# Will this change to a Trainium2 kernel pass its check?

The kernel runs 3 model parts in a row (nomic, lumina, bloom560) on the 8 cores of one Trainium2 chip. It is written with Tile and Bass and kept as a source tree under src/, which a build step joins into one file. The check builds it, runs it in the instruction-level simulator with the race detector on, and compares the outputs with a reference. The source before the change passes.

## The change

~~~diff
--- a/src/bloom/attention.py
+++ b/src/bloom/attention.py
@@ -7,7 +7,7 @@
 def prepare(core):
     t, v = core.t, core.nc.vector
     core.dve.by(v.memset(t["b_Q"][:, :, :], 0.0))
-    core.dve.by(v.memset(t["b_qk"][:, :], 0.0))
+    core.dve.by(v.memset(t["b_qk"][:, :, :, :], 0.0))
     core.dve.by(v.memset(t["b_one"][:, :], 1.0))
     core.dve.by(v.memset(t["b_ones"][:, :], 1.0))
 def loads(core):
@@ -15,16 +15,16 @@
     key = 4 * np.arange(128)[None, :] + np.arange(4)[:, None]
     table = core.nc.inline_tensor((PAST - key).reshape(1, PAST).astype(np.float32))
     after = core.now()
-    core.stream.load("b_alibi", t["b_alibi"][:, :], table[:, :].to_broadcast([32, PAST]), after)
-    for h in range(2):
-        src = core.ins["bloom560_slope"][h:h + 1].unsqueeze(0).to_broadcast([B, 1])
-        core.stream.load("b_slope", t["b_slope"][B * h:B * (h + 1), 0:1], src, after)
+    core.stream.load("b_alibi", t["b_alibi"][:, :], table[:, :].to_broadcast([128, PAST]), after)
+    core.stream.load("b_slope", t["b_slope"][:, :], core.ins["bloom560_slope"].unsqueeze(0).to_broadcast([128, 2]), after)
 def bias(core):
-    t, v = core.t, core.nc.vector
+    t, v, heads = core.t, core.nc.vector, core.c["spread_f32"]
     core.stream.need(v, "b_alibi", "b_slope")
-    stat = t["b_stat"]
-    core.dve.by(v.tensor_scalar_mul(stat[:, SLOPE:SLOPE + 1], t["b_slope"][:, 0:1], -1.0)).wait(v)
-    core.dve.by(v.tensor_scalar_mul(t["b_alibi"][:, :], t["b_alibi"][:, :], stat[:, SLOPE:SLOPE + 1]))
+    slope = t["b_stat"][:, SLOPE:SLOPE + 1]
+    core.dve.by(v.tensor_mul(slope, t["b_slope"][:, 0:1], heads[:, 0:1])).wait(v)
+    core.dve.by(v.scalar_tensor_tensor(slope, t["b_slope"][:, 1:2], heads[:, 64:65], slope, core.alu.mult, core.alu.add)).wait(v)
+    core.dve.by(v.tensor_scalar_mul(slope, slope, -1.0)).wait(v)
+    core.dve.by(v.tensor_scalar_mul(t["b_alibi"][:, :], t["b_alibi"][:, :], slope))
 def scores(core):
     t, v, pe = core.t, core.nc.vector, core.nc.tensor
     core.dve.mark().wait(v)
@@ -33,15 +33,18 @@
     for h in range(2):
         rows = slice(64 * h, 64 * (h + 1))
         core.dve.by(v.tensor_copy(flat[rows, B * h:B * h + 33 * (B - 1) + 1:33], q[rows, :]))
-        ready = core.dve.by(v.tensor_mul(t["b_qk"][rows, B * h:B * (h + 1)], q[rows, :], k[rows, :]))
+        four = lambda view: view[rows, :].unsqueeze(1).to_broadcast([64, 4, B])
+        ready = core.dve.by(v.tensor_mul(t["b_qk"][rows, :, h, :], four(q), four(k)))
     bank, small = core.side.next(), core.side.next()
-    ps = bank.take(pe)[0:32, :]
+    ps = bank.take(pe)
     ready.wait(pe)
     for m in core.kt_ready:
         m.wait(pe)
-    accumulate(core, ps, [(t["b_Q"][:, b, :], t["b_KT"][:, b, :]) for b in range(B)])
-    new = small.take(pe)[0:32, 0:1]
-    done = core.pe.by(accumulate(core, new, [(t["b_qk"][:, :], t["b_one"][:, :])]))
+    for i in range(4):
+        for c in range(4):
+            accumulate(core, ps[32 * c:32 * (c + 1), :], [(t["b_Q"][:, 4 * c + i, :], t["b_KT"][:, 4 * c + i, :])], start=i == 0, stop=i == 3)
+    new = small.take(pe)[:, 0:1]
+    done = core.pe.by(accumulate(core, new, [(t["b_qk"][:, :, :, :].rearrange("p c h b -> p (c h b)"), t["b_one"][:, :])]))
     yield
     stat, sc = t["b_stat"], t["b_scores"]
     done.wait(v)
@@ -56,12 +59,12 @@
     core.dve.by(v.reciprocal(stat[:, INV:INV + 1], stat[:, SUM:SUM + 1])).wait(v)
     core.dve.by(v.tensor_mul(stat[:, NEW:NEW + 1], t["b_P"][:, PAST:PAST + 1], stat[:, INV:INV + 1])).wait(v)
     for i, col in enumerate((INV, NEW)):
-        core.dve.by(v.tensor_scalar_mul(t["b_diag"][:, i, :], core.c["stack16_f32"][0:32, :], stat[:, col:col + 1]))
+        core.dve.by(v.tensor_scalar_mul(t["b_diag"][:, i, :], core.c["pick_f32"], stat[:, col:col + 1]))
     core.p_ready = done
 def mix(core):
     t, v, pe = core.t, core.nc.vector, core.nc.tensor
     bank = core.side.next()
-    ps = half_words(bank.take(pe))[:, 0:128].rearrange("p (j r) -> p j r", r=32)
+    ps = half_words(bank.take(pe))[:, 0:512].rearrange("p (j r) -> p j r", r=128)
     core.p_ready.wait(pe)
     done = core.pe.by(transposes(core, [(ps[:, j, :], t["b_P"][:, 128 * j:128 * (j + 1)]) for j in range(4)]))
     yield
@@ -73,12 +76,13 @@
     core.stream.need(pe, "b_V")
     turned.wait(pe)
     spread = ps[:, 64:64 + 2 * B]
-    accumulate(core, spread, [(core.c["spread_f32"][0:32, :], t["b_diag"][:, :, :].rearrange("p i b -> p (i b)"))])
+    accumulate(core, spread, [(core.c["spread_f32"], t["b_diag"][:, :, :].rearrange("p i b -> p (i b)"))])
     for part in range(4):
         for b in range(4 * part, 4 * part + 4):
             for h in range(2):
+                row = 32 * (b // 4) + B * h + b
                 accumulate(core, ps[64 * h:64 * (h + 1), b:b + 1],
-                           [(t["b_V"][:, b, h, 64 * j:64 * (j + 1)], t["b_PT"][:, j, B * h + b:B * h + b + 1]) for j in range(4)])
+                           [(t["b_V"][:, b, h, 64 * j:64 * (j + 1)], t["b_PT"][:, j, row:row + 1]) for j in range(4)])
         done = core.pe.by(core.last_matmul)
         yield
     done.wait(v)
--- a/src/bloom/out.py
+++ b/src/bloom/out.py
@@ -1,3 +1,4 @@
+from src.common.glu import two_halves
 from src.common.mm import accumulate
 from src.bloom.config import B, D, FT, KD
 from src.bloom.norm import norm
@@ -32,17 +33,11 @@
     bank.give(mark)
     core.hid_ready = core.on_act(t["b_hid"][:, :, :], t["b_pre"][:, :, :], "Gelu_apprx_tanh", (mark,))
 def parts(core, exchange):
-    t, v, pe = core.t, core.nc.vector, core.nc.tensor
+    t, pe = core.t, core.nc.tensor
     core.stream.need(pe, "b_wd")
     core.hid_ready.wait(pe)
-    for j in range(2):
-        cols = slice(512 * j, 512 * (j + 1))
-        bank = core.side.next()
-        ps = bank.take(pe)[0:B, :]
-        done = core.pe.by(accumulate(core, ps, [(t["b_hid"][:, m, :], t["b_wd"][:, m, cols]) for m in range(FT)]))
-        done.wait(v)
-        mark = core.dve.by(v.tensor_copy(t["b_part"][:, cols], ps))
-        bank.give(mark)
+    mark = two_halves(core, core.side.next(), B, [t["b_hid"][:, m, :] for m in range(FT)],
+                      lambda cols: [t["b_wd"][:, m, cols] for m in range(FT)], t["b_part"])
     return exchange.post("b_parts", lambda r: [(to, t["b_parts"][B * r:B * (r + 1), :], t["b_part"][:, :]) for to in range(8)], [mark])
 def total(core, came):
     t, v, pe = core.t, core.nc.vector, core.nc.tensor
--- a/src/bloom/plan.py
+++ b/src/bloom/plan.py
@@ -10,9 +10,9 @@
     Region(core, P_WORK, P_WORK + 6144, (L_FFN, END)).take("b_wqkv", [128, KD, 384], BF16)
     a = Region(core, P_WORK + 9216, S, (L_FFN, END))
     a.take("b_wu", [128, KD, 128 * FT], BF16)
-    a.take("b_scores", [32, PAST + 4], F32)
-    a.take("b_alibi", [32, PAST], F32)
-    a.take("b_P", [32, PAST + 4], BF16)
+    a.take("b_scores", [128, PAST + 4], F32)
+    a.take("b_alibi", [128, PAST], F32)
+    a.take("b_P", [128, PAST + 4], BF16)
     Region(core, F1, WO, (L_FFN, END)).take("b_wd", [128, FT, D], BF16)
     c = Region(core, F2 + 6144 + 3072 + 6528, P, (L_FFN, END))
     c.take("b_wo", [128, KD, 128], BF16)
@@ -31,12 +31,12 @@
     s.take("b_mom", [128, 3, B], F32)
     s.take("b_qkv", [128, 3, B], F32)
     s.take("b_Q", [128, B, 32], BF16)
-    s.take("b_qk", [128, 32], F32)
+    s.take("b_qk", [128, 4, 2, B], F32)
     s.take("b_one", [128, 1], F32)
-    s.take("b_slope", [32, 1], BF16)
-    s.take("b_stat", [32, 8], F32)
-    s.take("b_diag", [32, 2, B], F32)
-    s.take("b_PT", [128, 4, 32], BF16)
+    s.take("b_slope", [128, 2], BF16)
+    s.take("b_stat", [128, 8], F32)
+    s.take("b_diag", [128, 2, B], F32)
+    s.take("b_PT", [128, 4, 128], BF16)
     s.take("b_mix", [128, B], BF16)
     s.take("b_mid", [128, 2, B], F32)
     s.take("b_y", [128, B], F32)
--- a/src/common/attention.py
+++ b/src/common/attention.py
@@ -82,7 +82,9 @@
         self.units, maxima, self.beside = self._plan(order)
         for f in maxima:
             f()
+            self.core.warm(self.product, self.unit // 256)
     def open(self):
+        self.core.warm(self.product, 4)
         self._rows(*self.units[0])
     def run(self):
         units = len(self.units)
@@ -90,7 +92,8 @@
         later = {}
         for u in range(units):
             for kt in range(n):
-                step = kt + LAG if u == 0 else max(kt + LAG, RESUME + kt // 2)
+                resume = RESUME if self.beside[u] else RESUME + 1
+                step = kt + LAG if u == 0 else max(kt + LAG, resume + kt // 2)
                 later.setdefault(u * n + step, []).append((u, kt))
         for u in range(units):
             self.rows_ready.wait(self.core.nc.tensor)
--- a/src/common/consts.py
+++ b/src/common/consts.py
@@ -16,8 +16,8 @@
     stack = {n: (p[:, None] % n == np.arange(n)[None, :]) * 1.0 for n in (16, 32, 64)}
     narrow = dict(ident=np.eye(128), halves=halves, pairs=pairs, heads=(p[:, None] // E == p[None, :] // E) * 1.0,
                   stack32=stack[32], stack64=stack[64], stack16=stack[16])
-    wide = dict(ident=np.eye(128), stack16=stack[16], mean=np.full((128, 128), 1.0 / 1024),
-                spread=(p[:, None] // 16 == p[None, :] // E) * 1.0)
+    wide = dict(ident=np.eye(128), pick=stack[16] * (p[:, None] // 32 == np.arange(16)[None, :] // 4),
+                mean=np.full((128, 128), 1.0 / 1024), spread=(p[:, None] // 16 % 2 == p[None, :] // E) * 1.0)
     return narrow, wide
 def _load(core, region, name, parts):
     table = core.nc.inline_tensor(np.concatenate(list(parts.values()), axis=1).astype(np.float32))
@@ -29,7 +29,7 @@
     for name, a in parts.items():
         core.c[name + suffix] = tile[:, at:at + a.shape[1]]
         at += a.shape[1]
-def load(core, region, epsilons):
+def load(core, region, epsilons, tables):
     v, (narrow, wide) = core.nc.vector, _matrices()
     core.c = {}
     first = {"ident": wide.pop("ident")}
@@ -39,6 +39,7 @@
     core.stream.need(v, "ident_f32")
     core.c["ident"] = ident[:, :]
     core.ident_ready = core.dve.by(v.tensor_copy(ident[:, :], core.c["ident_f32"]))
+    tables()
     staged = _load(core, Region(core, STAGING, STAGING + 2560, (N_PREP, N_PREP)), "const", narrow)
     tile = region.take("const_bf16", list(staged.shape), BF16)
     _name(core, tile, narrow, "")
--- a/src/common/glu.py
+++ b/src/common/glu.py
@@ -22,6 +22,18 @@
     banks[1].give(mark)
     s.give(mark)
     return mark
+def two_halves(core, bank, rows, lhsT, weights, out):
+    pe, v = core.nc.tensor, core.nc.vector
+    ps = bank.take(pe)
+    halves = [(ps[32 * j:32 * j + rows, :], weights(slice(512 * j, 512 * (j + 1)))) for j in range(2)]
+    for k, a in enumerate(lhsT):
+        for half, w in halves:
+            accumulate(core, half, [(a, w[k])], start=k == 0, stop=k == len(lhsT) - 1)
+    core.pe.by(core.last_matmul).wait(v)
+    for j, (half, _) in enumerate(halves):
+        mark = core.dve.by(v.tensor_copy(out[:, 512 * j:512 * (j + 1)], half))
+    bank.give(mark)
+    return mark
 def copy_out(core, on_act, out, ps, done):
     if on_act:
         return core.on_act(out, ps, "Copy", (done,))
--- a/src/lumina/ffn.py
+++ b/src/lumina/ffn.py
@@ -1,5 +1,5 @@
 from concourse import bass
-from src.common.glu import copy_out, tile
+from src.common.glu import copy_out, tile, two_halves
 from src.common.mm import accumulate
 from src.common.sems import Ring, Slot
 from src.lumina.config import BLOCK, EARLY, FT, KD, NEXT, PAIR
@@ -50,16 +50,12 @@
             units.load(2)
     return mark
 def early(core, exchange, ready):
-    t, pe, v = core.t, core.nc.tensor, core.nc.vector
+    t, pe = core.t, core.nc.tensor
     ready.wait(pe)
     core.stream.need(pe, "l_d0", "l_d1")
-    for j in range(2):
-        cols = slice(512 * j, 512 * (j + 1))
-        bank = core.side.next()
-        ps = bank.take(pe)[0:NEXT, :]
-        pairs = [(t["l_hidb"][:, m, :], core.l_units.view["d", m // 2][:, m % 2, cols]) for m in range(EARLY)]
-        mark = copy_out(core, False, t["l_bpart"][:, cols], ps, core.pe.by(accumulate(core, ps, pairs)))
-        bank.give(mark)
+    units = core.l_units.view
+    mark = two_halves(core, core.side.next(), NEXT, [t["l_hidb"][:, m, :] for m in range(EARLY)],
+                      lambda cols: [units["d", m // 2][:, m % 2, cols] for m in range(EARLY)], t["l_bpart"])
     return exchange.post("l_bparts", lambda r: [(to, t["l_bparts"][NEXT * r:NEXT * (r + 1), :], t["l_bpart"][:, :]) for to in range(8)], [mark])
 PIECES = ((0, 512), (512, 512), (1024, 256), (1280, 256))
 def _down(core, units, which, cols, ps, between):
--- a/src/nomic/inputs.py
+++ b/src/nomic/inputs.py
@@ -19,7 +19,7 @@
     for side, h in enumerate((pid & 1, (pid + 1) & 1)):
         for n, name in enumerate(("nomic_cos", "nomic_sin")):
             tab = core.ins[name]
-            load("tables", t["n_cs"][:, n, 5 * side:5 * side + 4, :], _side(tab[256:, :], h, 4).rearrange("i p c -> p i c"))
+            load("tables", t["n_cs"][:, n, 5 * side:5 * side + 4, :], _side(tab[256:, :], h, 128))
             load("tables", t["n_cs"][:, n, 5 * side + 4, :], _side(tab[0:256, :], h, 1)[0])
 def _projections(core, pid, names):
     w = core.t["n_wqkv"]
--- a/src/nomic/prep.py
+++ b/src/nomic/prep.py
@@ -44,7 +44,8 @@
         at = 4 * BLOCK * (tile // 5)
         out = t["n_tabT"][:, :, at:at + 4 * BLOCK].rearrange("p r (i j) -> p r i j", j=BLOCK)
         if count == 4:
-            pairs = [(out[:, r, :, 0:MAIN], ps.rearrange("p (i r c) -> p r i c", i=4, r=2)[:, r]) for r in range(2)]
+            pairs = [(out[:, r, :, 0:MAIN].rearrange("p i (q j) -> p i q j", j=4),
+                      ps.rearrange("p (j r i q) -> p r i q j", j=4, r=2, i=4)[:, r]) for r in range(2)]
         else:
             pairs = [(out[:, r, :, MAIN:], ps.rearrange("p (r i j) -> p r i j", r=2, i=4)[:, r]) for r in range(2)]
         marks = [_moved(core, n % 2 == 0, o, s, done) for o, s in pairs]
--- a/src/schedule.py
+++ b/src/schedule.py
@@ -35,8 +35,7 @@
 from src.nomic import prep, qkv as n_qkv
 from src.nomic.config import D, MAIN, REST, T, UNIT
 def begin(core, region):
-    consts.load(core, region, (1e-05, 1e-06))
-    n_in.tables(core)
+    consts.load(core, region, (1e-05, 1e-06), lambda: n_in.tables(core))
     n_in.early(core)
     core.params = Params(core, region)
     for name in ("g_a", "b_a", "g_m", "b_m"):
~~~

## Review

The diff gives consts.load a fourth parameter and calls tables() between the copy of ident and the staged load of the constants; in the wide dict it also replaces stack16 by a new table, pick, and changes the formula of spread. The question from that hunk: which waits do the staged tables in src/common/consts.py have, and which names does core.c hold after the change?

~~~text
$ cat -n src/common/consts.py | sed -n '1,70p'
1	import numpy as np
2	from src.common.arena import Region
3	from src.common.core import BF16, F32
4	from src.common.layout import WO
5	from src.common.stages import N_PREP
6	E = 64
7	STAGING = WO + 33664
8	def _matrices():
9	    p = np.arange(128)
10	    halves = np.zeros((128, 128))
11	    pairs = np.zeros((128, 128))
12	    for m in range(128):
13	        e = m % E
14	        halves[m + 32 if e < 32 else m - 32, m] = -1.0 if e < 32 else 1.0
15	        pairs[m ^ 1, m] = -1.0 if e % 2 == 0 else 1.0
16	    stack = {n: (p[:, None] % n == np.arange(n)[None, :]) * 1.0 for n in (16, 32, 64)}
17	    narrow = dict(ident=np.eye(128), halves=halves, pairs=pairs, heads=(p[:, None] // E == p[None, :] // E) * 1.0,
18	                  stack32=stack[32], stack64=stack[64], stack16=stack[16])
19	    wide = dict(ident=np.eye(128), stack16=stack[16], mean=np.full((128, 128), 1.0 / 1024),
20	                spread=(p[:, None] // 16 == p[None, :] // E) * 1.0)
21	    return narrow, wide
22	def _load(core, region, name, parts):
23	    table = core.nc.inline_tensor(np.concatenate(list(parts.values()), axis=1).astype(np.float32))
24	    tile = region.take(name, list(table.shape), F32)
25	    core.front.load(name, tile[:, :], table[:, :])
26	    return tile
27	def _name(core, tile, parts, suffix):
28	    at = 0
29	    for name, a in parts.items():
30	        core.c[name + suffix] = tile[:, at:at + a.shape[1]]
31	        at += a.shape[1]
32	def load(core, region, epsilons):
33	    v, (narrow, wide) = core.nc.vector, _matrices()
34	    core.c = {}
35	    first = {"ident": wide.pop("ident")}
36	    _name(core, _load(core, region, "ident_f32", first), first, "_f32")
37	    narrow.pop("ident")
38	    ident = region.take("ident_bf16", [128, 128], BF16)
39	    core.stream.need(v, "ident_f32")
40	    core.c["ident"] = ident[:, :]
41	    core.ident_ready = core.dve.by(v.tensor_copy(ident[:, :], core.c["ident_f32"]))
42	    staged = _load(core, Region(core, STAGING, STAGING + 2560, (N_PREP, N_PREP)), "const", narrow)
43	    tile = region.take("const_bf16", list(staged.shape), BF16)
44	    _name(core, tile, narrow, "")
45	    _name(core, _load(core, region, "const_f32", wide), wide, "_f32")
46	    core.cast = lambda: (core.stream.need(v, "const"), core.dve.by(v.tensor_copy(tile[:, :], staged[:, :])))
47	    eps = region.take("const_eps", [128, len(epsilons)], F32)
48	    for i, e in enumerate(epsilons):
49	        core.dve.by(v.memset(eps[:, i:i + 1], e))
50	        core.c[f"eps{e}"] = eps[:, i:i + 1]
~~~

Lines 28-31 name slices of the tables in dict order, and line 19's stack16 in the wide dict becomes pick, so core.c loses stack16_f32 and keeps stack16 from line 18. The question from the replaced entry: which lines in src still read stack16_f32, spread_f32, mean_f32 or the bloom tiles b_stat, b_diag, b_qk?

~~~text
$ grep -rnE 'stack16|spread_f32|mean_f32|pick_f32|b_stat"|b_diag|b_qk"|b_PT|b_slope|def warm|\.warm\(|core\.side =|consts\.load|n_in\.tables' src
src/bloom/norm.py:9:    done = core.pe.by(accumulate(core, ps, [(core.c["mean_f32"], src[:, :, :].rearrange("p k b -> p (k b)"))]))
src/bloom/plan.py:34:    s.take("b_qk", [128, 32], F32)
src/bloom/plan.py:36:    s.take("b_slope", [32, 1], BF16)
src/bloom/plan.py:37:    s.take("b_stat", [32, 8], F32)
src/bloom/plan.py:38:    s.take("b_diag", [32, 2, B], F32)
src/bloom/plan.py:39:    s.take("b_PT", [128, 4, 32], BF16)
src/bloom/attention.py:10:    core.dve.by(v.memset(t["b_qk"][:, :], 0.0))
src/bloom/attention.py:21:        core.stream.load("b_slope", t["b_slope"][B * h:B * (h + 1), 0:1], src, after)
src/bloom/attention.py:24:    core.stream.need(v, "b_alibi", "b_slope")
src/bloom/attention.py:25:    stat = t["b_stat"]
src/bloom/attention.py:26:    core.dve.by(v.tensor_scalar_mul(stat[:, SLOPE:SLOPE + 1], t["b_slope"][:, 0:1], -1.0)).wait(v)
src/bloom/attention.py:36:        ready = core.dve.by(v.tensor_mul(t["b_qk"][rows, B * h:B * (h + 1)], q[rows, :], k[rows, :]))
src/bloom/attention.py:44:    done = core.pe.by(accumulate(core, new, [(t["b_qk"][:, :], t["b_one"][:, :])]))
src/bloom/attention.py:46:    stat, sc = t["b_stat"], t["b_scores"]
src/bloom/attention.py:59:        core.dve.by(v.tensor_scalar_mul(t["b_diag"][:, i, :], core.c["stack16_f32"][0:32, :], stat[:, col:col + 1]))
src/bloom/attention.py:69:    turned = core.dve.by(v.tensor_copy(t["b_PT"][:, :, :], ps))
src/bloom/attention.py:76:    accumulate(core, spread, [(core.c["spread_f32"][0:32, :], t["b_diag"][:, :, :].rearrange("p i b -> p (i b)"))])
src/bloom/attention.py:81:                           [(t["b_V"][:, b, h, 64 * j:64 * (j + 1)], t["b_PT"][:, j, B * h + b:B * h + b + 1]) for j in range(4)])
src/bloom/qkv.py:10:        inst = pe.matmul(ps[:, k, :], lhsT=t["l_bparts"][:, 128 * k:128 * (k + 1)], rhs=core.c["stack16"], start=True, stop=True)
src/bloom/out.py:56:        accumulate(core, ps, [(core.c["stack16"], t["b_parts"][:, cols])], stop=False)
src/schedule.py:38:    consts.load(core, region, (1e-05, 1e-06))
src/schedule.py:39:    n_in.tables(core)
src/schedule.py:53:    core.warm(core.banks.slot[4], 8)
src/schedule.py:88:    core.warm(core.banks.slot[7], 10)
src/schedule.py:165:    core.warm(core.banks.slot[7], 12)
src/schedule.py:179:    core.warm(core.banks.slot[7], 8)
src/common/core.py:31:    def warm(self, bank, n):
src/common/consts.py:18:                  stack32=stack[32], stack64=stack[64], stack16=stack[16])
src/common/consts.py:19:    wide = dict(ident=np.eye(128), stack16=stack[16], mean=np.full((128, 128), 1.0 / 1024),
src/nomic/prep.py:33:        core.warm(core.banks.slot[4], 2)
src/lumina/ffn.py:37:    core.l_down, core.side = core.banks.ring(0, 1), core.banks.ring(2, 3)
~~~

Line 59 of src/bloom/attention.py is the one printed reader of stack16_f32, and the diff rewrites it, while b_qk, b_stat, b_diag and b_PT are read in that file and placed in src/bloom/plan.py. The question from these lines: in the old attention file, which slices and waits stay around the hunks?

~~~text
$ cat -n src/bloom/attention.py | sed -n '1,80p'
1	import numpy as np
2	from concourse import mybir
3	from src.common.banks import half_words
4	from src.common.mm import accumulate, transposes
5	from src.bloom.config import B, PAST, SCALE
6	TOP, SUM, INV, NEW, SLOPE = range(5)
7	def prepare(core):
8	    t, v = core.t, core.nc.vector
9	    core.dve.by(v.memset(t["b_Q"][:, :, :], 0.0))
10	    core.dve.by(v.memset(t["b_qk"][:, :], 0.0))
11	    core.dve.by(v.memset(t["b_one"][:, :], 1.0))
12	    core.dve.by(v.memset(t["b_ones"][:, :], 1.0))
13	def loads(core):
14	    t = core.t
15	    key = 4 * np.arange(128)[None, :] + np.arange(4)[:, None]
16	    table = core.nc.inline_tensor((PAST - key).reshape(1, PAST).astype(np.float32))
17	    after = core.now()
18	    core.stream.load("b_alibi", t["b_alibi"][:, :], table[:, :].to_broadcast([32, PAST]), after)
19	    for h in range(2):
20	        src = core.ins["bloom560_slope"][h:h + 1].unsqueeze(0).to_broadcast([B, 1])
21	        core.stream.load("b_slope", t["b_slope"][B * h:B * (h + 1), 0:1], src, after)
22	def bias(core):
23	    t, v = core.t, core.nc.vector
24	    core.stream.need(v, "b_alibi", "b_slope")
25	    stat = t["b_stat"]
26	    core.dve.by(v.tensor_scalar_mul(stat[:, SLOPE:SLOPE + 1], t["b_slope"][:, 0:1], -1.0)).wait(v)
27	    core.dve.by(v.tensor_scalar_mul(t["b_alibi"][:, :], t["b_alibi"][:, :], stat[:, SLOPE:SLOPE + 1]))
28	def scores(core):
29	    t, v, pe = core.t, core.nc.vector, core.nc.tensor
30	    core.dve.mark().wait(v)
31	    q, k = t["b_qkv"][:, 0, :], t["b_qkv"][:, 1, :]
32	    flat = t["b_Q"][:, :, :].rearrange("p b c -> p (b c)")
33	    for h in range(2):
34	        rows = slice(64 * h, 64 * (h + 1))
35	        core.dve.by(v.tensor_copy(flat[rows, B * h:B * h + 33 * (B - 1) + 1:33], q[rows, :]))
36	        ready = core.dve.by(v.tensor_mul(t["b_qk"][rows, B * h:B * (h + 1)], q[rows, :], k[rows, :]))
37	    bank, small = core.side.next(), core.side.next()
38	    ps = bank.take(pe)[0:32, :]
39	    ready.wait(pe)
40	    for m in core.kt_ready:
41	        m.wait(pe)
42	    accumulate(core, ps, [(t["b_Q"][:, b, :], t["b_KT"][:, b, :]) for b in range(B)])
43	    new = small.take(pe)[0:32, 0:1]
44	    done = core.pe.by(accumulate(core, new, [(t["b_qk"][:, :], t["b_one"][:, :])]))
45	    yield
46	    stat, sc = t["b_stat"], t["b_scores"]
47	    done.wait(v)
48	    core.dve.by(v.scalar_tensor_tensor(sc[:, 0:PAST], ps, SCALE, t["b_alibi"][:, :], core.alu.mult, core.alu.add))
49	    mark = core.dve.by(v.tensor_scalar_mul(sc[:, PAST:PAST + 1], new, SCALE))
50	    bank.give(mark)
51	    small.give(mark)
52	    mark.wait(v)
53	    top = core.dve.by(v.tensor_reduce(stat[:, TOP:TOP + 1], sc[:, 0:PAST + 1], mybir.AxisListType.X, mybir.AluOpType.max, negate=True))
54	    done = core.on_act(t["b_P"][:, 0:PAST + 1], sc[:, 0:PAST + 1], "Exp", (top,), bias=stat[:, TOP:TOP + 1], accum_out=stat[:, SUM:SUM + 1])
55	    done.wait(v)
56	    core.dve.by(v.reciprocal(stat[:, INV:INV + 1], stat[:, SUM:SUM + 1])).wait(v)
57	    core.dve.by(v.tensor_mul(stat[:, NEW:NEW + 1], t["b_P"][:, PAST:PAST + 1], stat[:, INV:INV + 1])).wait(v)
58	    for i, col in enumerate((INV, NEW)):
59	        core.dve.by(v.tensor_scalar_mul(t["b_diag"][:, i, :], core.c["stack16_f32"][0:32, :], stat[:, col:col + 1]))
60	    core.p_ready = done
61	def mix(core):
62	    t, v, pe = core.t, core.nc.vector, core.nc.tensor
63	    bank = core.side.next()
64	    ps = half_words(bank.take(pe))[:, 0:128].rearrange("p (j r) -> p j r", r=32)
65	    core.p_ready.wait(pe)
66	    done = core.pe.by(transposes(core, [(ps[:, j, :], t["b_P"][:, 128 * j:128 * (j + 1)]) for j in range(4)]))
67	    yield
68	    done.wait(v)
69	    turned = core.dve.by(v.tensor_copy(t["b_PT"][:, :, :], ps))
70	    bank.give(turned)
71	    bank = core.side.next()
72	    ps = bank.take(pe)
73	    core.stream.need(pe, "b_V")
74	    turned.wait(pe)
75	    spread = ps[:, 64:64 + 2 * B]
76	    accumulate(core, spread, [(core.c["spread_f32"][0:32, :], t["b_diag"][:, :, :].rearrange("p i b -> p (i b)"))])
77	    for part in range(4):
78	        for b in range(4 * part, 4 * part + 4):
79	            for h in range(2):
80	                accumulate(core, ps[64 * h:64 * (h + 1), b:b + 1],
~~~

The diff drops line 59's cut to 32 rows; of the loads, lines 22-27 wait for b_alibi and b_slope alone, while the new bias also reads spread_f32 on the vector engine. Open hazards: unwaited const_f32, region overflow, bank order, matmul groups at partitions 32 to 96, table layout, warm writes. The question from src/nomic/prep.py's hunk: how does the tables load get waited and transposed?

~~~text
$ cat -n src/nomic/prep.py | sed -n '1,62p'
1	from src.common.banks import half_words
2	from src.common.core import BF16
3	from src.common.mm import transposes
4	from src.nomic.config import BLOCK, D, KD, MAIN, REST
5	def _places(tensor, tile):
6	    side, i = divmod(tile, 5)
7	    at = 4 * BLOCK * side
8	    if i < 4:
9	        return tensor[:, :, at + BLOCK * i:at + BLOCK * i + MAIN]
10	    return tensor[:, :, at:at + 4 * BLOCK].rearrange("p k (i j) -> p k i j", j=BLOCK)[:, :, :, MAIN:]
11	def _moved(core, on_dve, out, in_, done):
12	    if on_dve:
13	        done.wait(core.nc.vector)
14	        return core.dve.by(core.nc.vector.tensor_copy(out, in_))
15	    return core.on_act(out, in_, "Copy", (done,))
16	def tables(core):
17	    v, cs, x = core.nc.vector, core.t["n_cs"], core.t["n_x_nat"]
18	    core.stream.need(v, "tables")
19	    for n in range(2):
20	        out = x[:, :, D + 128 * n:D + 128 * (n + 1)].rearrange("p t (r c) -> p t r c", c=32)
21	        core.dve.by(v.tensor_copy(out, cs[:, n, :, :].unsqueeze(2).to_broadcast([128, 10, 4, 32])))
22	    return core.dve.mark()
23	def turn_x(core, ring, tiles):
24	    t, pe = core.t, core.nc.tensor
25	    for tile in tiles:
26	        core.stream.need(pe, f"x{tile - tile % 5 % 2 if tile % 5 < 4 else tile}")
27	        bank = ring.next()
28	        ps = half_words(bank.take(pe))[:, 0:D].rearrange("p (k c) -> p k c", c=128)
29	        done = core.pe.by(transposes(core, [(ps[:, k, :], t["n_x_nat"][:, tile, 128 * k:128 * (k + 1)]) for k in range(KD)]))
30	        out = _places(t["n_xT"], tile)
31	        src = ps if tile % 5 < 4 else ps.rearrange("p k (i j) -> p k i j", j=REST)
32	        bank.give(_moved(core, tile % 2 == 0, out, src, done))
33	        core.warm(core.banks.slot[4], 2)
34	def turn_tables(core, ring, ready):
35	    t, pe = core.t, core.nc.tensor
36	    ready.wait(pe)
37	    for n, tile in enumerate((0, 5, 4, 9)):
38	        count = 4 if tile % 5 == 0 else 1
39	        bank = ring.next()
40	        ps = half_words(bank.take(pe))[:, 0:256 * count]
41	        moves = [(ps[:, 256 * i + 128 * r:256 * i + 128 * (r + 1)], t["n_x_nat"][:, tile + i, D + 128 * r:D + 128 * (r + 1)])
42	                 for i in range(count) for r in range(2)]
43	        done = core.pe.by(transposes(core, moves))
44	        at = 4 * BLOCK * (tile // 5)
45	        out = t["n_tabT"][:, :, at:at + 4 * BLOCK].rearrange("p r (i j) -> p r i j", j=BLOCK)
46	        if count == 4:
47	            pairs = [(out[:, r, :, 0:MAIN], ps.rearrange("p (i r c) -> p r i c", i=4, r=2)[:, r]) for r in range(2)]
48	        else:
49	            pairs = [(out[:, r, :, MAIN:], ps.rearrange("p (r i j) -> p r i j", r=2, i=4)[:, r]) for r in range(2)]
50	        marks = [_moved(core, n % 2 == 0, o, s, done) for o, s in pairs]
51	        bank.give(marks[-1])
~~~

Lines 16-18 wait for tables on the vector engine, and line 47 places slot i, column c at block i; the diff's view places slot j, column 32*i+q at block i, offset 4*q+j. The question from the hunk at load("tables", ...): what split does _side in src/nomic/inputs.py give for 128, and which queue carries the loads?

~~~text
$ cat -n src/nomic/inputs.py | sed -n '1,40p'
1	from concourse import bass
2	from src.common.heads import columns
3	from src.nomic.config import D, MAIN, REST
4	def early(core):
5	    t, load, pid = core.t, core.stream.load, core.pid
6	    sides = (pid & 1, (pid + 1) & 1)
7	    for side, h in enumerate(sides):
8	        mains = _side(core.ins["nomic_x"][256:, :], h, 4).rearrange("i p c -> p i c")
9	        for i in (0, 2):
10	            load(f"x{5 * side + i}", t["n_x_nat"][:, 5 * side + i:5 * side + i + 2, 0:D], mains[:, i:i + 2, :])
11	        load(f"x{5 * side + 4}", t["n_x_nat"][:, 5 * side + 4, 0:D], _side(core.ins["nomic_x"][0:256, :], h, 1)[0])
12	        if side == 0:
13	            _projections(core, pid, ("w_kA", "w_qA"))
14	    _projections(core, pid, ("w_B", "w_v"))
15	def _side(rows, h, tiles):
16	    return rows.rearrange("(two i p) c -> two i p c", two=2, i=tiles)[bass.ds(h, 1)].squeeze(0)
17	def tables(core):
18	    t, load, pid = core.t, core.front.load, core.front_pid
19	    for side, h in enumerate((pid & 1, (pid + 1) & 1)):
20	        for n, name in enumerate(("nomic_cos", "nomic_sin")):
21	            tab = core.ins[name]
22	            load("tables", t["n_cs"][:, n, 5 * side:5 * side + 4, :], _side(tab[256:, :], h, 4).rearrange("i p c -> p i c"))
23	            load("tables", t["n_cs"][:, n, 5 * side + 4, :], _side(tab[0:256, :], h, 1)[0])
24	def _projections(core, pid, names):
25	    w = core.t["n_wqkv"]
26	    pair, single = columns((pid >> 1) & 1)
27	    views = {n: core.ins[f"nomic_w_{n}"].rearrange("(k p) c -> p k c", p=128) for n in "qkv"}
28	    for name, at, source, first, n in (("w_kA", 0, "k", pair, 128), ("w_qA", 128, "q", pair, 128), ("w_B", 256, "q", single, 64),
29	                                       ("w_B", 320, "k", single, 64), ("w_v", 384, "v", pair, 128), ("w_v", 512, "v", single, 64)):
30	        if name in names:
31	            core.stream.load(name, w[:, :, at:at + n], views[source][:, :, bass.ds(first, n)])
32	def late(core):
33	    ins, t, load, block = core.ins, core.t, core.stream.load, (core.pid & 1) * 4 + ((core.pid >> 1) & 3)
34	    load("n_x_own", t["n_x_main"][:, :], ins["nomic_x"][bass.ds(256 + block * MAIN, MAIN), :])
35	    load("n_x_own", t["n_x_rest"][:, :], ins["nomic_x"][bass.ds(block * REST, REST), :])
36	    load("n_wo", t["n_wo"][:, :, :], ins["nomic_w_o"].rearrange("(k p) c -> p k c", p=128))
37	    for i, name in enumerate(("g_a", "b_a", "g_m", "b_m")):
38	        load("n_rows", t["n_rows"][:, i, :], ins[f"nomic_{name}"].unsqueeze(0).to_broadcast([128, D]))
39	    _matrix(core, "gate", ())
40	def _matrix(core, name, after):
~~~

Lines 42 and 45 of src/common/consts.py send const and const_f32 through core.front.load at line 25, and line 46 waits for const through core.stream.need, which takes names. The question from those calls: in src/common/stream.py, how does load bind a name to a semaphore and a queue, and does need for one name also cover loads made earlier or later?

~~~text
$ cat -n src/common/stream.py | sed -n '1,60p'
1	from src.common.sems import Count
2	class Stream:
3	    def __init__(self, tc, eng, name, ring, landed):
4	        self.eng, self.issued, self.landed = eng, 0, landed
5	        self.counts = [Count(tc, f"{name}{i}") for i in range(ring)]
6	    def load(self, name, out, in_, after=()):
7	        count = self.counts[self.issued % len(self.counts)]
8	        self.issued += 1
9	        count.wait(self.eng, count.n)
10	        for m in after:
11	            m.wait(self.eng)
12	        mark = count.by(self.eng.dma_start(out=out, in_=in_), 16)
13	        self.landed.setdefault(name, []).append(mark)
14	        return mark
15	    def hold(self, *marks):
16	        for m in marks:
17	            m.wait(self.eng)
18	    def need(self, eng, *names):
19	        for name in names:
20	            for m in self.landed[name]:
21	                m.wait(eng)
~~~

Line 16 with 128 gives partition i, slot p the row 4*i+p, matching the prep view if MAIN is 128; stream.py lines 18-21 show that need waits for the marks of the named loads. const_f32 stays open. The question: which lines in src wait for const_f32 or call bias?

~~~text
$ grep -rnE '"const_f32|"const"|bias\(core|bias\(\)|\.bias|b_norm|norm\(core|scores\(core|def accumulate|def transposes|pe\.matmul|pe\.transpose|front_pid|core\.front|MAIN.*=|^(S|P|P_WORK|END|F1|F2|WO)\b|Region\(core.*S\b|Region\(core, S' src
src/bloom/norm.py:15:def norm(core, x, gain, bias):
src/bloom/plan.py:7:    Region(core, KEYS, F1, (L_QKV, B_ATT)).take("b_KT", [128, B, PAST], BF16)
src/bloom/plan.py:11:    a = Region(core, P_WORK + 9216, S, (L_FFN, END))
src/bloom/attention.py:22:def bias(core):
src/bloom/attention.py:28:def scores(core):
src/bloom/qkv.py:10:        inst = pe.matmul(ps[:, k, :], lhsT=t["l_bparts"][:, 128 * k:128 * (k + 1)], rhs=core.c["stack16"], start=True, stop=True)
src/bloom/qkv.py:23:    yield from norm(core, t["b_x"], "b_g_a", "b_b_a")
src/bloom/out.py:20:    yield from norm(core, x, "b_g_m", "b_b_m")
src/bloom/out.py:59:            pe.matmul(ps[:, 128 * i:128 * (i + 1)], lhsT=t["b_x"][:, k, :], rhs=core.c["ident_f32"], start=False, stop=False, skip_group_check=True)
src/schedule.py:107:    l_fold.biases(core).wait(act)
src/schedule.py:128:    b_att.bias(core)
src/schedule.py:129:    yield from b_att.scores(core)
src/schedule.py:216:        core.pid, core.front_pid = nc.sync.partition_id(), nc.scalar.partition_id()
src/common/mm.py:1:def accumulate(core, out, pairs, start=True, stop=True, **kw):
src/common/mm.py:7:def transposes(core, moves):
src/common/consts.py:25:    core.front.load(name, tile[:, :], table[:, :])
src/common/consts.py:42:    staged = _load(core, Region(core, STAGING, STAGING + 2560, (N_PREP, N_PREP)), "const", narrow)
src/common/consts.py:45:    _name(core, _load(core, region, "const_f32", wide), wide, "_f32")
src/common/consts.py:46:    core.cast = lambda: (core.stream.need(v, "const"), core.dve.by(v.tensor_copy(tile[:, :], staged[:, :])))
src/common/rope.py:10:        self.bias, self.gain, self.gained, self.eps = bias, gain, gained, eps
src/common/rope.py:39:            squared = core.on_act(sq.view[:, :], ps, "Square", bias=job.norm.bias)
src/common/layout.py:4:P_WORK = P_MOD + 12288
src/nomic/config.py:4:MAIN, REST = 128, 32
src/nomic/inputs.py:18:    t, load, pid = core.t, core.front.load, core.front_pid
src/nomic/prep.py:47:            pairs = [(out[:, r, :, 0:MAIN], ps.rearrange("p (i r c) -> p r i c", i=4, r=2)[:, r]) for r in range(2)]
src/nomic/prep.py:49:            pairs = [(out[:, r, :, MAIN:], ps.rearrange("p (r i j) -> p r i j", r=2, i=4)[:, r]) for r in range(2)]
src/lumina/plan.py:15:    Region(core, P, P_FOLDED, (N_PREP, N_FFN)).take("l_wraw", [128, KD, 3 * 64 * HEADS], BF16)
src/lumina/plan.py:16:    Region(core, P_FOLDED, P_MOD, (N_FFN, L_QKV)).take("l_wf", [128, KX, 3 * 64 * HEADS], BF16)
src/lumina/plan.py:17:    Region(core, P_MOD, P_TABLES, (N_PREP, N_OUT)).take("l_wmod", [128, KD, MODS * 128], BF16)
src/lumina/plan.py:19:    e = Region(core, P_TABLES, S, (N_PREP, N_ATT))
src/lumina/plan.py:21:    Region(core, P_TABLES, S, (N_FFN, L_OUT)).take("l_m2", [128, D], BF16)
src/lumina/plan.py:25:    Region(core, P_WORK, S, (N_FFN, N_FFN)).take("l_fold", [128, 2, 3 * 64 * HEADS], F32)
src/lumina/plan.py:26:    Region(core, P_WORK, S, (N_FIN, N_FIN)).take("l_xn", [128, D // 2], BF16)
src/lumina/plan.py:28:    core.t["l_rope_at"] = Region(core, P_WORK, P_TABLES, (L_QKV, L_QKV))
src/lumina/plan.py:33:    Region(core, o.at, S, (L_FIN, L_FIN)).take("l_gated_y", [128, 512], F32)
src/lumina/plan.py:46:    s = Region(core, S, END, (N_PREP, L_FIN))
src/lumina/plan.py:66:    Region(core, W + 9 * 6144, KEYS, (L_QKV, L_ATT)).take("l_KA", [128, T], BF16)
src/lumina/out_proj.py:64:        inst = pe.transpose(ps[:, k, :], t["l_x2"][0:NEXT, 128 * k:128 * (k + 1)], core.c["ident_f32"][0:NEXT, 0:NEXT])
~~~

The grep finds const_f32 named by src/common/consts.py line 45 alone, and core.front used at consts.py line 25 and inputs.py line 18; the diff would place its load last on that stream. The question from src/bloom/norm.py line 9, which reads mean_f32: does norm wait for that load in any other form before the read?

~~~text
$ cat -n src/bloom/norm.py | sed -n '1,40p'
1	from concourse import mybir
2	from src.common.mm import accumulate
3	from src.bloom.config import B, EPS, KD
4	def _average(core, src, out):
5	    pe, v = core.nc.tensor, core.nc.vector
6	    bank = core.side.next()
7	    ps = bank.take(pe)[:, 0:KD * B]
8	    core.dve.mark().wait(pe)
9	    done = core.pe.by(accumulate(core, ps, [(core.c["mean_f32"], src[:, :, :].rearrange("p k b -> p (k b)"))]))
10	    yield
11	    done.wait(v)
12	    mark = core.dve.by(v.tensor_reduce(out, ps.rearrange("p (k b) -> p b k", k=KD), mybir.AxisListType.X, mybir.AluOpType.add))
13	    bank.give(mark)
14	    mark.wait(v)
15	def norm(core, x, gain, bias):
16	    t, v = core.t, core.nc.vector
17	    c, sq, mom = t["b_c"], t["b_sq"], t["b_mom"]
18	    wide = lambda row: mom[:, row:row + 1, :].to_broadcast([128, KD, B])
19	    column = lambda name: core.params.col(name, 0, KD).unsqueeze(2).to_broadcast([128, KD, B])
20	    yield from _average(core, x, mom[:, 0, :])
21	    core.dve.by(v.tensor_sub(c[:, :, :], x[:, :, :], wide(0))).wait(v)
22	    core.dve.by(v.tensor_mul(sq[:, :, :], c[:, :, :], c[:, :, :])).wait(v)
23	    yield from _average(core, sq, mom[:, 1, :])
24	    ln = core.on_act(mom[:, 2, :], mom[:, 1, :], "Ln", (core.dve.mark(),), bias=core.c[f"eps{EPS}"])
25	    inv = core.on_act(mom[:, 2, :], mom[:, 2, :], "Exp", (ln,), scale=-0.5)
26	    core.dve.by(v.tensor_mul(c[:, :, :], c[:, :, :], column(gain))).wait(v)
27	    inv.wait(v)
28	    core.dve.by(v.tensor_mul(c[:, :, :], c[:, :, :], wide(2))).wait(v)
29	    core.h_ready = core.dve.by(v.tensor_add(t["b_h"][:, :, :], c[:, :, :], column(bias)))
30	    for _ in range(3):
31	        yield
~~~

Lines 8-9 of src/bloom/norm.py make the tensor engine wait for a vector mark, not for const_f32; the load's completion is known there if an earlier wait covers it. The question: which lines build the front stream, with what ring, who reads landed, and which need calls could reach const_f32 after it becomes the last front load?

~~~text
$ grep -rnE 'landed|Stream\(|\.front\b|\.need\(|\.hold\(|\.cast\b' src
src/bloom/attention.py:24:    core.stream.need(v, "b_alibi", "b_slope")
src/bloom/attention.py:73:    core.stream.need(pe, "b_V")
src/bloom/cache.py:13:    core.stream.need(pe, "b_K")
src/bloom/qkv.py:26:    core.stream.need(pe, "b_wqkv")
src/bloom/out.py:8:    core.stream.need(pe, "b_wo")
src/bloom/out.py:23:    core.stream.need(pe, "b_wu")
src/bloom/out.py:36:    core.stream.need(pe, "b_wd")
src/bloom/out.py:49:    core.stream.need(pe, "b_bias")
src/schedule.py:60:    core.cast()
src/schedule.py:63:    core.stream.need(pe, "w_kA", "w_qA", "w_B")
src/schedule.py:116:    core.stream.hold(far)
src/schedule.py:174:    core.stream.hold(came)
src/common/params.py:23:        core.stream.need(pe, "params")
src/common/core.py:15:        landed = {}
src/common/core.py:16:        self.stream, self.front = Stream(tc, nc.sync, "stream", 12, landed), Stream(tc, nc.scalar, "front", 12, landed)
src/common/stream.py:3:    def __init__(self, tc, eng, name, ring, landed):
src/common/stream.py:4:        self.eng, self.issued, self.landed = eng, 0, landed
src/common/stream.py:13:        self.landed.setdefault(name, []).append(mark)
src/common/stream.py:20:            for m in self.landed[name]:
src/common/consts.py:25:    core.front.load(name, tile[:, :], table[:, :])
src/common/consts.py:39:    core.stream.need(v, "ident_f32")
src/common/consts.py:46:    core.cast = lambda: (core.stream.need(v, "const"), core.dve.by(v.tensor_copy(tile[:, :], staged[:, :])))
src/nomic/inputs.py:18:    t, load, pid = core.t, core.front.load, core.front_pid
src/nomic/ffn.py:9:    core.stream.need(pe, "n_wg", "n_wu")
src/nomic/ffn.py:34:    core.stream.need(core.nc.tensor, "n_wd")
src/nomic/out_proj.py:9:    core.stream.need(pe, "n_wo", "n_x_own")
src/nomic/out_proj.py:56:    core.stream.need(v, "n_rows")
src/nomic/qkv.py:21:    core.stream.need(pe, "w_v")
src/nomic/prep.py:18:    core.stream.need(v, "tables")
src/nomic/prep.py:26:        core.stream.need(pe, f"x{tile - tile % 5 % 2 if tile % 5 < 4 else tile}")
src/lumina/mod.py:7:    core.stream.need(pe, "l_wmod")
src/lumina/fold.py:15:                core.stream.need(eng, "l_wraw")
src/lumina/fold.py:30:    core.stream.need(pe, "l_wraw")
src/lumina/ffn.py:30:            self.core.stream.need(self.core.nc.tensor, f"l_{name}{m // 2}")
src/lumina/ffn.py:55:    core.stream.need(pe, "l_d0", "l_d1")
src/lumina/ffn.py:68:        core.stream.need(core.nc.tensor, f"l_d{m // 2}", f"l_d{m // 2 + 1}")
src/lumina/out_proj.py:8:    core.stream.need(pe, "l_wo")
src/lumina/prep.py:6:    core.stream.need(v, "l_tables")
~~~

src/common/core.py line 16 gives front a ring of 12 on nc.scalar; 1 ident, 8 tables, const and const_f32 make 11 loads, so each keeps its own count, and no need call names const_f32, before or after. Order on one queue may then decide. The question: which other DMAs in src go out on the scalar engine?

~~~text
$ grep -rnE 'dma_start|nc\.scalar|remote|act\.dma|class Count|class Exchange|Exchange\(|all_engine_barrier|barrier|drain' src
src/schedule.py:50:    pe, v, act = core.nc.tensor, core.nc.vector, core.nc.scalar
src/schedule.py:193:    act, fin = core.nc.scalar, core.count("fin")
src/schedule.py:214:    exchange, done = Exchange(core), {}
src/schedule.py:216:        core.pid, core.front_pid = nc.sync.partition_id(), nc.scalar.partition_id()
src/schedule.py:222:        nc.sync.dma_start(out=outs[0][:, :], in_=core.dram["n_y0"][:, :])
src/schedule.py:224:            nc.sync.dma_start(out=outs[1][:, first:first + n], in_=core.dram[f"l_y1{q}"][:, :])
src/schedule.py:225:        nc.sync.dma_start(out=outs[2][:, :], in_=core.t["b_out"][:, :])
src/common/core.py:16:        self.stream, self.front = Stream(tc, nc.sync, "stream", 12, landed), Stream(tc, nc.scalar, "front", 12, landed)
src/common/core.py:37:        self.nc.scalar.preload_act_table_set("natural_log_exp_and_others")
src/common/core.py:42:            m.wait(self.nc.scalar)
src/common/core.py:43:        return self.act.by(self.nc.scalar.activation(out, in_, getattr(mybir.ActivationFunctionType, func), **kw))
src/common/stream.py:12:        mark = count.by(self.eng.dma_start(out=out, in_=in_), 16)
src/common/rope.py:34:        raw.take(core.nc.scalar)
src/common/rope.py:38:            sq.take(core.nc.scalar)
src/common/rope.py:56:        ln, inv = slot.take(core.nc.scalar)
src/common/attention.py:125:        p.take(core.nc.scalar)
src/common/attention.py:142:        self.sums.take(core.nc.scalar)
src/common/exchange.py:51:            pool.remote_dma_fused(batch, local_sem=self.left.sem)
src/common/exchange.py:65:class Exchange:
src/common/sems.py:6:class Count:
src/common/glu.py:15:    s.take(core.nc.scalar)
src/lumina/fold.py:14:            for eng in (core.nc.scalar, core.nc.vector):
src/lumina/fold.py:22:        tmp.take(core.nc.scalar)
~~~

The scalar engine starts no DMA in src besides those of front, so with the change const_f32 is the last on that queue and no later tables load follows it. The question that decides whether this loses a guard: how do the docs order DMAs of one queue against each other?

~~~text
$ grep -rnE '([Rr]ace|happens.before|vector.clock).*([Dd][Mm][Aa]|queue|FIFO|order)|([Dd][Mm][Aa]|queue).*(FIFO|in order|happens.before|\brace)' docs
(library or docs, not printed)
~~~

The docs grep pointed, among others, to docs/trainium-docs/engines/05-dma-engines.md lines 131 and 425: on one queue of a single SDMA engine, descriptors begin in order but overlap. It did not show the detector's rule. The question for lib/concourse: does the detector order DMAs of one queue, and does it judge by clocks or by times?

~~~text
$ grep -rnE '[Rr]ace.?[Dd]etect.*([Dd][Mm][Aa]|queue|clock|order)|([Dd][Mm][Aa]|queue|ring).*(FIFO|happens.before|\brac(e|es|y)\b)|happens.before|vector.clock.*race' lib/concourse
(library or docs, not printed)
~~~

The lib grep pointed to race_detector.pyi line 75 and sdma_sim.py line 233: clocks exist and each packet's ring place is recorded, but the FIFO rule itself was not shown. The heaviest hazard is the const_f32 load, now last on front. The question for the run: does an access without a covering wait appear, or do Tile's own waits cover it?

## Verdict

1. The diff calls tables() before the const and const_f32 loads; front order becomes ident, 8 tables loads (inputs.py 19-23), const, const_f32.
2. stream.py 18-21 waits for the named loads. The need grep shows no wait named const_f32; consts.py 46 waits for const. core.py 16 gives front 12 counts for 11 loads, so no count is reused and no ring wait helps.
3. Before, tables followed const_f32 on that queue, and prep.py 18 made the vector engine wait for tables. norm.py 8-9 waits for a vector mark before reading mean_f32. Cover through queue order is likely what guarded it.
4. Now nothing read covers const_f32: const and tables precede it, and the dma_start grep shows no later scalar-engine DMA. norm.py 9, bias, b_diag and the spread product read it without a covering wait. This weighs most: likely data race. The detector's FIFO rule and automatic waits by Tile were not settled.
5. Closed: table layout (inputs.py 16, row 4*i+p, against the prep view with MAIN 128, config.py 4); stack16_f32 has one reader, attention.py 59, which is rewritten; core.c still has stack16 (consts.py 18).
6. Open: sizes in bloom/plan.py, PSUM groups at partitions 32 to 96, bank order in two_halves, warm writes and the resume step in common/attention.py. Each is weighed as less likely.

Forecast: data race.

## The check

~~~text
tile_stack_nomic_lumina_bloom560.py: 47 modules, 2161 lines
E   concourse.bass_interp.WorkerRaceCondition: Worker process crashed during simulation: 1 (exit code 1), 2 (exit code 1), 3 (exit code 1), 4 (exit code 1), 7 (exit code 1)
E   Worker 1 raised bass_rust.RaceCondition: Single-core race (core 0)
E   READ(timed_kernel/const_f32_263) without proper synchronization with prior op WRITE(timed_kernel/const_f32_263) that updates front10 to 16, but this READ only waited on front10 >= 0. The prior op is SDMA packets on HWDGE queue of Activation (qActDynamicHW) engines 0,1,2,3,4,5,6,7,8,9,10,11,12,13,14,15 (#10 on engine 0).
E   Prior Instruction I-264 : ACT DMACopy out=[dt.float32@timed_kernel/const_f32_263_set:[[272, 128], [1, 272]]] in=[dt.float32@timed_kernel/table_262_set:[[272, 128], [1, 272]]] queue=qActDynamicHW mode=Copy oob_is_err=True cce_op=AluOpType.bypass single_packet=False ant_dge_precooked=True  update:S[front10]+=16 layer=timed_kernel
E   Current Instruction I-3801 :  PE Matmult wait:S[dve]>=342 out=[dt.float32@psum_all_set+1024:[[4096, 128], [1, 128]]] in=[dt.float32@timed_kernel/b_x_216_set:[[128, 128], [1, 128]], dt.float32@timed_kernel/const_f32_263_set+16:[[272, 128], [1, 128]]] start_tensor_calc=True stop_tensor_calc=True tile_size=(128, 128) tile_position=(0, 0)  update:S[pe]++1 layer=timed_kernel
E   Prior WRITE AP: PhysicalAccessPattern(ap=[[272, 128], [1, 272]], offset=0, dtype=dt.float32, dynamic_ap_info=None, memref='timed_kernel/const_f32_263', memsetref='timed_kernel/const_f32_263_set', shape_register=None, bass_ap=None)
E   Current READ AP: PhysicalAccessPattern(ap=[[272, 128], [1, 128]], offset=16, dtype=dt.float32, dynamic_ap_info=None, memref='timed_kernel/const_f32_263', memsetref='timed_kernel/const_f32_263_set', shape_register=None, bass_ap=None)
E   Shadow view of prior WRITE:29
E   Shadow view of current READ:2324
E   Prior Instruction Traceback:
E     File "test_sim_stack_nomic_lumina_bloom560.py", line 1161, in test_tile_stack_nomic_lumina_bloom560
E       _rtest()
E     File "test_sim_stack_nomic_lumina_bloom560.py", line 867, in test_tile_stack_nomic_lumina_bloom560
E       _ret = tile_stack_nomic_lumina_bloom560_kernel(tc, ins, outs)
E     File "src/main.py:8, in tile_stack_nomic_lumina_bloom560_kernel
E       schedule__run(tc, ins, outs)
E     File "src/schedule.py:216, in schedule__run
E       schedule__begin(core, region)
E     File "src/schedule.py:38, in schedule__begin
E       common_consts__load(core, region, (1e-05, 1e-06), lambda: nomic_inputs__tables(core))
E     File "src/common/consts.py:46, in common_consts__load
E       common_consts___name(core, common_consts___load(core, region, "const_f32", wide), wide, "_f32")
E     File "src/common/consts.py:25, in common_consts___load
E       core.front.load(name, tile[:, :], table[:, :])
E     File "src/common/stream.py:12, in load
E       mark = count.by(self.eng.dma_start(out=out, in_=in_), 16)
E   Current Instruction Traceback:
E     File "test_sim_stack_nomic_lumina_bloom560.py", line 1161, in test_tile_stack_nomic_lumina_bloom560
E       _rtest()
E     File "test_sim_stack_nomic_lumina_bloom560.py", line 867, in test_tile_stack_nomic_lumina_bloom560
E       _ret = tile_stack_nomic_lumina_bloom560_kernel(tc, ins, outs)
E     File "src/main.py:8, in tile_stack_nomic_lumina_bloom560_kernel
E       schedule__run(tc, ins, outs)
E     File "src/schedule.py:217, in schedule__run
E       schedule__lumina(core, exchange, *schedule__nomic(core, exchange))
E     File "src/schedule.py:185, in schedule__lumina
E       hid = lumina_ffn__hidden(core, core.l_units, range(lumina_config__EARLY, lumina_config__FT), between)
E     File "src/lumina/ffn.py:46, in lumina_ffn__hidden
E       mark = common_glu__tile(core, units.lhsT("g", m), units.lhsT("u", m), [t["l_H"][:, k, 0:width] for k in range(lumina_config__KD)], width, core.l_silu, dests, between)
E     File "src/common/glu.py:13, in common_glu__tile
...
E     File "src/common/mm.py:4, in common_mm__accumulate
E       inst = core.nc.tensor.matmul(out, lhsT=lhsT, rhs=rhs, start=start and i == 0, stop=stop and i == last, **kw)
E   caused by RuntimeError: in instruction I-3801: OpDebugInfo(OpDebugInfoData { op_name: None, tensorizer_id: None, filename: Some("tile_stack_nomic_lumina_bloom560.py"), lineno: Some(321), bass_funcname: Some("common_mm__accumulate"), kernel_name: Some("test_tile_stack_nomic_lumina_bloom560:timed_kernel"), 
E   (The other workers' errors are in this exception's `raised`, and on stderr.)
1 failed
~~~

## Finding the cause

The run answers the question: PE reads mean_f32 in I-3801 while front10, the const_f32 load's count, was waited for only at 0, so no other wait covered it. The question from the core.cast call at src/schedule.py line 59: does the vector engine pass there before the bloom norm, with tables and const already awaited?

~~~text
$ cat -n src/schedule.py | sed -n '36,115p'
36	from src.nomic.config import D, MAIN, REST, T, UNIT
37	def begin(core, region):
38	    consts.load(core, region, (1e-05, 1e-06), lambda: n_in.tables(core))
39	    n_in.early(core)
40	    core.params = Params(core, region)
41	    for name in ("g_a", "b_a", "g_m", "b_m"):
42	        core.params.vector(f"n_{name}", core.ins[f"nomic_{name}"])
43	    l_in.vectors(core)
44	    b_cache.vectors(core)
45	    n_in.late(core)
46	    l_in.tables(core)
47	    l_in.projections(core)
48	def nomic(core, exchange):
49	    pe, v, act = core.nc.tensor, core.nc.vector, core.nc.scalar
50	    core.zeros_ready = core.dve.by(v.memset(core.t["zeros"][:, :], 0.0))
51	    padded = n_att.surround(core)
52	    core.warm(core.banks.slot[4], 8)
53	    core.ident_ready.wait(pe)
54	    turn = core.banks.ring(6, 7)
55	    prep.turn_x(core, turn, range(5))
56	    ready = prep.tables(core)
57	    prep.turn_x(core, turn, range(5, 10))
58	    prep.turn_tables(core, turn, ready)
59	    core.cast()
60	    core.mark_all(pe, v)
61	    rope = Rope(core, core.t["n_rope_at"], UNIT, "halves", core.banks.ring(0, 1), core.banks.ring(2, 3))
62	    core.stream.need(pe, "w_kA", "w_qA", "w_B")
63	    jobs = [n_qkv.keys_a(core, c) for c in range(4)] + [n_qkv.queries_a(core, c) for c in range(2)] + [n_qkv.single_b(core, c) for c in range(4)]
64	    vring = core.banks.ring(4, 5)
65	    for i, job in enumerate(jobs):
66	        rope.run(job)
67	        if i:
68	            n_qkv.value(core, vring, i - 1)
69	    rope.flush()
70	    n_qkv.value(core, vring, 9)
71	    core.params.turn(core.banks.slot[4])
72	    core.params.ready.wait(act)
73	    scond = l_mod.condition(core)
74	    core.pin_table()
75	    core.dve.mark().wait(pe)
76	    padded.wait(pe)
77	    n_in.ffn(core, core.now())
78	    l_in.modulation(core)
79	    att = n_att.bound(core)
80	    att.begin((0, 1))
81	    att.open()
82	    l_ready = l_prep.spread(core)
83	    core.act.mark().wait(pe)
84	    att.run()
85	    core.banks.unwide(att.wide)
86	    arrived = n_att.send(core, exchange, att.scaled)
87	    core.warm(core.banks.slot[7], 10)
88	    l_prep.turn(core, core.banks.ring(5, 6), l_ready)
89	    tiles = n_out.project(core, arrived)
90	    l_mod.matvec(core, range(5), scond)
91	    marks = n_out.normalize(core, tiles)
92	    came = n_out.send(core, exchange, marks)
93	    mod_came = l_mod.share(core, exchange, l_mod.matvec(core, range(5, 9), scond))
94	    x1 = n_out.natural(core)
95	    fold = l_fold.Fold(core, mod_came)
96	    hid = n_ffn.hidden(core, [came, *marks], fold.between)
97	    main_came, rest_came = n_ffn.sibling(core, exchange, hid)
98	    core.pin_table()
99	    x1.wait(pe)
100	    main, rest = n_ffn.own(core, main_came, rest_came)
101	    fed = core.pe.mark()
102	    b_cache.load_keys(core, [fed])
103	    y_main = n_fin.normalize(core, 0, MAIN, "main", *main)
104	    own = l_hand.turn(core, core.banks.slot[4], l_hand.normalize(core, y_main))
105	    near, far = l_hand.share(core, exchange, own)
106	    l_fold.biases(core).wait(act)
107	    y_rest = n_fin.normalize(core, 1, REST, "rest", *rest)
108	    lefts = [main_came.left, rest_came.left, *(m.left for m in arrived)]
109	    core.l_padded = l_att.surround(core, exchange, [*core.now(), *lefts])
110	    y_came = n_fin.gather(core, exchange, [y_main, y_rest, far])
111	    core.l_units = l_ffn.Units(core)
112	    l_fold.gates(core)
113	    banks = core.banks.ring(0, 1, 2, 3)
114	    core.kt_ready = [b_cache.turn(core, banks, two) for two in range(8)][-2:]
115	    core.stream.hold(far)
~~~

Line 59 answers the question: core.cast runs on the vector engine after prep.tables at line 56, long before b_att.bias, which the earlier grep placed at line 128; the printed lines do not show the bloom norm call. The question for this run: does awaiting const_f32 beside const in core.cast order every reported read, and does another fault of the change appear?

The message names a PE Matmult, I-3801, reading const_f32 at offset 16, the mean_f32 slice of norm.py line 9, against the ACT DMA I-264, which raises front10 to 16; the read has waited for front10 at 0. Front holds 1 ident, 8 tables, const and const_f32 loads, so the eleventh uses front10 and a ring of 12 never reuses it. No need call names const_f32. Previously it was third and the tables came after it on the same queue; the vector engine's wait for tables, passed on through the vector mark, then likely covered it by queue order. The added tables() line in consts.load put const_f32 last, so waits for tables and const cover what precedes it, not the load itself.

~~~diff
--- a/src/common/consts.py
+++ b/src/common/consts.py
@@ -44,7 +44,7 @@
     tile = region.take("const_bf16", list(staged.shape), BF16)
     _name(core, tile, narrow, "")
     _name(core, _load(core, region, "const_f32", wide), wide, "_f32")
-    core.cast = lambda: (core.stream.need(v, "const"), core.dve.by(v.tensor_copy(tile[:, :], staged[:, :])))
+    core.cast = lambda: (core.stream.need(v, "const", "const_f32"), core.dve.by(v.tensor_copy(tile[:, :], staged[:, :])))
     eps = region.take("const_eps", [128, len(epsilons)], F32)
     for i, e in enumerate(epsilons):
         core.dve.by(v.memset(eps[:, i:i + 1], e))
~~~

The check likely passes: the vector engine waits for front10 at core.cast, and the later vector mark carries that to the tensor engine in norm. The tables load stays early. The parts of the change that were not read in full, such as the warm writes and PSUM groups, could still show a fault.

~~~text
tile_stack_nomic_lumina_bloom560.py: 47 modules, 2161 lines
Relative error of output 0 in the simulator: 4.426e-03
Relative error of output 1 in the simulator: 5.024e-03
Relative error of output 2 in the simulator: 6.356e-03
1 passed
~~~

## Why

In src/common/consts.py the change placed the tables loads ahead of const and const_f32, so const_f32 became the last front load on the Activation queue. No need call in src named it. The failing run raised RaceCondition: PE Matmult I-3801 read const_f32 after waiting only for front10 >= 0, while its load, I-264, raises front10 to 16. With the new load order kept, adding const_f32 to the vector engine's wait in core.cast made the check pass. Before the change the awaited tables loads followed const_f32 on that queue and likely covered it; the runs do not isolate that.

Here const_f32 without a named wait passed with the awaited tables loads issued after it, failed with them issued before it, and passed in that new order once awaited by name.

Read before the verdict: src/common/consts.py:1-70, src/bloom/attention.py:1-80, src/nomic/prep.py:1-62, src/nomic/inputs.py:1-40, src/common/stream.py:1-60, src/bloom/norm.py:1-40.
